# Will this change to a Trainium2 kernel pass its check?

The kernel runs 3 model parts in a row (siglip, confl, internlm) on the 8 cores of one Trainium2 chip. It is written with Tile and Bass and kept as a source tree under src/, which a build step joins into one file. The check builds it, runs it in the instruction-level simulator with the race detector on, and compares the outputs with a reference. The source before the change passes.

## The change

~~~diff
--- a/src/common/plan.py
+++ b/src/common/plan.py
@@ -39,8 +39,9 @@
                 ("csq", F, 128, 2, 4), ("ctot", F, 128, 2, 4), ("cstall", F, 128, 8, 8), ("cn", BF, 128, 4, 128))
     yield chain(68288, 70336, ("inverse", BF, 128, 3, 128))
     yield chain(67776, 86272, ("it1", F, 128, 256), ("it2", F, 128, 128), ("rot", F, 128, 128), ("prod", F, 128, 256), ("vT", BF, 128, 128),
-                ("vN", BF, 128, 128), ("qI", BF, 128, 128, 2), ("sT", F, 128, 256), ("im", F, 128, 4), ("isum", F, 128, 8),
-                ("iP", F, 128, 2, 128), ("iPb", BF, 128, 2, 128), ("idiag", BF, 128, 2, 128), ("iPT", BF, 128, 128, 2), ("mixI", BF, 128, 2, 128), ("y2o", BF, 128, 256))
+                ("vN", BF, 128, 128), ("qI", BF, 128, 128, 2), ("sT", F, 128, 256), ("im", F, 128, 6), ("isum", F, 128, 10),
+                ("iP", F, 128, 2, 128), ("iPb", BF, 128, 2, 128), ("idiag", BF, 128, 2, 128), ("iPT", BF, 128, 128, 2), ("mixI", BF, 128, 2, 128), ("y2o", BF, 128, 256),
+                ("rms1", F, 128, 1), ("rms", F, 128, 1), ("rscale", F, 128, 1))
 def weights():
     yield chain(86272, 94464, ("normS", BF, 128, 2, 288), ("normL", BF, 128, 10, 256))
     yield chain(94880, 128480, ("sw_qkv", BF, 128, 3, 9, 144), ("sw_o", BF, 128, 2, 1152), ("sw_up", BF, 128, 9, 538), ("sw_down", BF, 128, 5, 1152))
--- a/src/common/sems.py
+++ b/src/common/sems.py
@@ -3,10 +3,10 @@
 vec_in1 vec_in2 vec_in3 qk_pe qk_dve qk_act v_pe
 v_act v_dve res_pe h1_act h1_dve vec_in cst_dve vec_pe vec_dve rot_pe rot_dve
 rot_act tab_pe tab_dve norm_in row_in glu_pe glu_act glu_dve cv_pe cv_dve cv_tr
-cv_act sent sent0 norm_in2 y2_pe y2_act kt_pe kt_act il_pe il_dve il_act il_sq fold_dve il_fold
+cv_act sent sent0 il_rms norm_in2 y2_pe y2_act kt_pe kt_act il_pe il_dve il_act il_sq fold_dve il_fold
 fold_pe fold_w fold_k hand_pe y_dve""".split()
 HALVES = ["own_pe", "own_dve", "own_act", "res_in"]
-REMOTE = ["gat0", "gat1", "sct00", "sct01", "sct10", "sct11", "conv", "yout0", "yout1", "yout2", "last", "free", "hello"]
+REMOTE = ["gat0", "gat1", "sct00", "sct01", "sct10", "sct11", "conv", "yout0", "yout1", "yout2", "last", "free", "hello", "rms"]
 class Sems:
     def __init__(self, tc):
         for n in LOCAL:
--- a/src/internlm/mix.py
+++ b/src/internlm/mix.py
@@ -1,4 +1,4 @@
-from src.common import exchange, outputs
+from src.common import exchange, mlp, outputs
 from src.common.exchange import ARRIVE
 from src.common.warm import warm
 from src.internlm import plan
@@ -6,10 +6,11 @@
 BANKS = (7, 4)
 OUT = 0
 def residual(nc, a, s):
-    nc.tensor.wait_ge(s.il_dve, 1)
-    nc.tensor.matmul(a.f32(6, 256), a["perm"][:, :], a["y1_1"][:, :], start=True, stop=True).then_inc(s.y2_pe, 1)
+    mlp.free(nc, s, 2)
+    nc.tensor.wait_ge(s.y_dve, 3)
+    nc.tensor.matmul(a.f32(2, 256), a["perm"][:, :], a["y1_1"][:, :], start=True, stop=True).then_inc(s.y2_pe, 1)
     nc.scalar.wait_ge(s.y2_pe, 1)
-    nc.scalar.copy(a["y2"][:, :], a.f32(6, 256)).then_inc(s.y2_act, 1)
+    nc.scalar.copy(a["y2"][:, :], a.f32(2, 256)).then_inc(s.y2_act, 1)
 def columns(a):
     return a["recv1"][:, 0:1, 0:256]
 def scatter(nc, a, s):
--- a/src/internlm/scores.py
+++ b/src/internlm/scores.py
@@ -1,4 +1,5 @@
 from concourse import mybir
+from src.common.exchange import ARRIVE
 from src.internlm.config import B, SCALE
 ALU = mybir.AluOpType
 ACT = mybir.ActivationFunctionType
@@ -31,17 +32,22 @@
     return a.bank[1][:, 256:258]
 def softmax(nc, a, s, gap):
     v, sc = a.f32(3, 256).rearrange("p (g s) -> p g s", g=2), nc.scalar
-    d, m, sn, t = nc.vector, a["im"], fresh(a), a["isum"]
+    d, m, t, r, scale = nc.vector, a["im"], a["isum"], a["rms"][:, 0:1], a["rscale"][:, 0:1]
+    sn = m[:, 4:6]
+    d.wait_ge(s.rms, ARRIVE)
+    d.tensor_scalar(scale, r, SCALE, None, ALU.mult)
+    d.wait_ge(s.il_pe, 5)
+    d.tensor_scalar(sn, fresh(a), r, None, ALU.mult)
     d.wait_ge(s.il_pe, 8)
     d.tensor_reduce(m[:, 0:2], v, AX.X, ALU.max)
     d.drain()
     d.tensor_tensor(m[:, 0:2], m[:, 0:2], sn, ALU.max)
     d.drain()
-    d.tensor_scalar(m[:, 2:4], m[:, 0:2], -SCALE, None, ALU.mult).then_inc(s.il_dve, 1)
+    d.tensor_scalar(m[:, 2:4], m[:, 0:2], scale, -1.0, ALU.mult, ALU.mult).then_inc(s.il_dve, 1)
     sc.wait_ge(s.il_dve, 4)
     for g in range(2):
-        sc.activation(a["iP"][:, g, :], v[:, g, :], ACT.Exp, bias=m[:, 2 + g : 3 + g], scale=SCALE, accum_out=t[:, g : g + 1])
-        x = sc.activation(t[:, 2 + g : 3 + g], sn[:, g : g + 1], ACT.Exp, bias=m[:, 2 + g : 3 + g], scale=SCALE)
+        sc.activation(a["iP"][:, g, :], v[:, g, :], ACT.Exp, bias=m[:, 2 + g : 3 + g], scale=scale, accum_out=t[:, g : g + 1])
+        x = sc.activation(t[:, 2 + g : 3 + g], sn[:, g : g + 1], ACT.Exp, bias=m[:, 2 + g : 3 + g], scale=scale)
     x.then_inc(s.il_act, 1)
     gap()
     d.wait_ge(s.il_act, 4)
@@ -52,8 +58,10 @@
     for g in range(2):
         x = d.tensor_scalar(a["iPb"][:, g, :], a["iP"][:, g, :], t[:, 6 + g : 7 + g], None, ALU.mult)
     x.then_inc(s.il_dve, 1)
+    d.tensor_scalar(t[:, 8:10], t[:, 2:4], r, None, ALU.mult)
+    d.drain()
     for g in range(2):
-        d.tensor_scalar(a["idiag"][:, g, :], a["ident"][:, :], t[:, 2 + g : 3 + g], t[:, 6 + g : 7 + g], ALU.mult, ALU.mult)
+        d.tensor_scalar(a["idiag"][:, g, :], a["ident"][:, :], t[:, 8 + g : 9 + g], t[:, 6 + g : 7 + g], ALU.mult, ALU.mult)
     nc.tensor.wait_ge(s.il_dve, 5)
     pt = a.b16(4, 256)
     for g in range(2):
--- a/src/internlm/spread.py
+++ b/src/internlm/spread.py
@@ -4,24 +4,24 @@
 from src.internlm.config import EPS
 ALU = mybir.AluOpType
 BANK = 6
-def square(nc, a, s):
+def turn(nc, a, s):
     v, y, tmp = nc.vector, a["y1_1"][:, :], a["tmp1"][:, 0:256]
     v.drain()
+    v.transpose(a["hsend1"][:, 0:256].rearrange("p (c t) -> p c t", c=8), y.rearrange("p (q c) -> p c q", c=8)).then_inc(s.il_dve, 1)
     v.tensor_tensor_reduce(tmp, y, y, 1.0, 0.0, ALU.mult, ALU.add, a["mv"][:, 1, 0:1]).then_inc(s.il_sq, 1)
-def average(nc, a, s, own_done):
+def launch(nc, a, s):
+    nc.gpsimd.wait_ge(s.il_dve, 1)
+    exchange.gather(nc, s, a["hall1"][:, :, 0:256], a["hsend1"][:, 0:256], s.gat[1])
+    nc.gpsimd.wait_ge(s.il_rms, 1)
+    nc.gpsimd.remote_dma_broadcast_einops(a["rms"][:, :], a["rms1"][16:32, :], remote_sem=s.rms, local_sem=s.sent, repeat="R i f -> S (R i) f")
+def average(nc, a, s):
     nc.tensor.wait_ge(s.il_sq, 1)
-    nc.tensor.wait_ge(s.own_dve[1], own_done)
     nc.tensor.matmul(a.f32(BANK, 1), a["gsum"][:, :], a["mv"][:, 1, 0:1], start=True, stop=True).then_inc(s.il_pe, 1)
-def normalize(nc, a, s):
-    v, tot, xn = nc.vector, a["tot"][:, 1, :], a["xn1"][:, 0:256]
+def factor(nc, a, s):
+    v, tot = nc.vector, a["tot"][:, 1, :]
     v.wait_ge(s.il_pe, 1)
     v.tensor_scalar(tot[:, 1:2], a.f32(BANK, 1), -1.0 / 256, -EPS, ALU.mult, ALU.add)
     r = rsqrt1(v, tot[:, 1:2], a["nw"][:, 1, :])
     v.drain()
-    v.tensor_scalar(xn, a["y1_1"][:, :], r, None, ALU.mult)
-    v.drain()
-    v.transpose(a["hsend1"][:, 0:256].rearrange("p (c t) -> p c t", c=8), xn.rearrange("p (q c) -> p c q", c=8)).then_inc(s.il_dve, 1)
-def launch(nc, a, s):
-    nc.gpsimd.wait_ge(s.il_dve, 1)
-    exchange.gather(nc, s, a["hall1"][:, :, 0:256], a["hsend1"][:, 0:256], s.gat[1])
+    v.tensor_copy(a["rms1"][:, :], r).then_inc(s.il_rms, 1)
 
--- a/src/prologue.py
+++ b/src/prologue.py
@@ -4,7 +4,7 @@
 from src.internlm import plan as iplan
 from src.siglip import entry, qkv
 from src.siglip import plan as splan
-def first(nc, a, s, stream, ins, vs, vc, vt):
+def first(nc, a, s, stream, ins, vs, vc, vt, rows):
     pid = nc.scalar.partition_id()
     entry.load(nc, a, s, ins, pid)
     splan.vectors(vs, ins)
@@ -12,6 +12,7 @@
     splan.load(nc, a, stream, ins)
     consts.make(nc, a, s)
     exchange.prepare(nc, s)
+    cplan.norm_rows(nc, s, ins, rows)
     cplan.vectors(vc, vt, ins)
     iplan.vectors(vc, vt, ins)
     cplan.vectors_pid(vc, ins, pid)
@@ -28,11 +29,10 @@
     nc.scalar.wait_ge(s.vec_pe, 1)
     nc.scalar.copy(a["biasA"][:, :], ps[:, 0:9])
     nc.scalar.copy(a["gainA"][:, :], ps[:, 9:18]).then_inc(s.col_act, 1)
-def small(nc, a, s, stream, ins, rows):
+def small(nc, a, s, stream, ins):
     for eng in (nc.scalar, nc.gpsimd):
         eng.wait_ge(s.gat[1], ARRIVE)
     splan.load_norm(nc, a, s, ins)
-    cplan.norm_rows(nc, s, ins, rows)
     splan.load_rows(nc, a, stream, ins)
     cplan.load_rows(nc, a, stream, ins)
 def bulk(nc, a, s, stream, ins, rows, pid):
--- a/src/schedule.py
+++ b/src/schedule.py
@@ -119,12 +119,13 @@
     def last_norm():
         own.average(nc, a, s, 1, 5)
         chain.final(nc, a, s, 1, 5)
-        spread.square(nc, a, s)
-    def last_spread():
-        spread.average(nc, a, s, 13)
-        spread.normalize(nc, a, s)
+        spread.turn(nc, a, s)
+    def last_factor():
+        spread.average(nc, a, s)
+        spread.factor(nc, a, s)
     rest = []
-    down2(1, 0, {0: last_norm, 2: last_spread}, rest)
+    last_norm()
+    down2(1, 0, {2: last_factor}, rest)
     spread.launch(nc, a, s)
     key(7)
     mix.residual(nc, a, s)
@@ -140,11 +141,8 @@
     iqkv.rotate(nc, a, s)
     scores.cached(nc, a, s, lambda: (own.seed(nc, a, s, 0, 5, 256), own.total(nc, a, s, 0, 5, 256)))
     scores.softmax(nc, a, s, lambda: own.add(nc, a, s, 0, 5, 256, 0.5))
-    own.rows(nc, a, s, 0, own.place(a, 0, 5, 256))
     outputs.arrived(nc.scalar, s.yout1, 1)
     nc.scalar.nop().then_inc(s.fin1, 1)
-    own.average(nc, a, s, 0, 5)
-    chain.final(nc, a, s, 0, 5)
 def run(tc, ins, outs):
     nc = tc.nc
     ins = {n: t[(slice(None),) * len(t.shape)] for n, t in ins.items()}
@@ -158,22 +156,25 @@
     norms = nc.dram_tensor("norms", [10, 1024], BF)
     done = {(s.fin, 1): [full[0][:, :]], (s.fin1, 1): [full[2][:, :]], (s.fin3, 1): [full[1][:, :]], (s.fin2, 1): a.listed(None, range(8)) + [norms[:, :]]}
     with tc.tile_critical(name="layers", done=done):
-        pid = prologue.first(nc, a, s, stream, ins, vs, vc, vt)
+        pid = prologue.first(nc, a, s, stream, ins, vs, vc, vt, norms[:, :])
         start.run(nc, a, s, stream, a["vecS"][:, vs.col["b_q"] :], lambda: prologue.first_columns(nc, a, s, vs), lambda: prologue.columns(nc, a, s, vs, vt, vc),
-                  lambda: prologue.small(nc, a, s, stream, ins, norms[:, :]))
+                  lambda: prologue.small(nc, a, s, stream, ins))
         prologue.bulk(nc, a, s, stream, ins, norms[:, :], pid)
         blocks(nc, a, s, stream, vs, vc, full)
         tail(nc, a, s, full)
+        mix.values(nc, a, s, stream)
+        mix.gather(nc, a, s)
+        own.rows(nc, a, s, 0, own.place(a, 0, 5, 256))
+        own.average(nc, a, s, 0, 5)
+        chain.final(nc, a, s, 0, 5)
         nc.gpsimd.wait_ge(s.y_dve, 4)
         outputs.send(nc, s, s.yout2, (full[1], a["y1_0"][:, :], 0))
-        mix.values(nc, a, s, stream)
         outputs.arrived(nc.scalar, s.yout2, 1)
         nc.scalar.nop().then_inc(s.fin3, 1)
-        mix.gather(nc, a, s)
         mix.project(nc, a, s, stream, 7)
         outputs.arrived(nc.sync, s.yout0, 2)
         nc.sync.nop().then_inc(s.fin, 1)
-        nc.gpsimd.wait_ge(s.sent, 16 * (1 + 24 + 15 + 1))
+        nc.gpsimd.wait_ge(s.sent, 16 * (1 + 24 + 15 + 2))
         nc.gpsimd.wait_ge(s.sent0, outputs.ENGINES.bit_count() * 5)
         nc.gpsimd.wait_ge(s.hello, 16)
         outputs.arrived(nc.gpsimd, s.last, 1)
~~~

## Review

The diff rewrites softmax in src/internlm/scores.py: it scales by a received factor rms and reads the fresh score after il_pe reaches 5. This look, from that hunk, asks which instructions produce fresh(a), which bank they write, and which increments of il_pe, il_dve and il_act stand in this file.

~~~text
$ cat -n src/internlm/scores.py | sed -n '1,75p'
1	from concourse import mybir
2	from src.internlm.config import B, SCALE
3	ALU = mybir.AluOpType
4	ACT = mybir.ActivationFunctionType
5	AX = mybir.AxisListType
6	LATE = 96
7	def cached(nc, a, s, hook):
8	    t, ps = nc.tensor, a.f32(2, 256)
9	    out = ps.rearrange("p (g b) -> p b g", g=2)
10	    t.wait_ge(s.il_dve, 2)
11	    for b in range(B):
12	        if b == LATE:
13	            t.wait_ge(s.il_dve, 3)
14	            for g in range(2):
15	                x = t.matmul(fresh(a)[:, g : g + 1], a["prod"][:, g * B : g * B + B], a["ones"][:, 0:1], start=True, stop=True, skip_group_check=True)
16	            x.then_inc(s.il_pe, 1)
17	        x = t.matmul(out[:, b, :], a["kTc"][:, b, :], a["qI"][:, b, :], start=b == 0, stop=b == B - 1, skip_group_check=True)
18	    x.then_inc(s.il_pe, 1)
19	    nc.scalar.wait_ge(s.il_pe, 6)
20	    nc.scalar.copy(a["sT"][:, :], ps).then_inc(s.il_act, 1)
21	    t.wait_ge(s.il_act, 1)
22	    t.transpose(a.b16(6, B), a["vT"][:, :], a["ident"][:, :]).then_inc(s.il_pe, 1)
23	    nc.scalar.wait_ge(s.il_pe, 7)
24	    nc.scalar.copy(a["vN"][:, :], a.b16(6, B)).then_inc(s.il_act, 1)
25	    t.wait_ge(s.il_act, 2)
26	    for g in range(2):
27	        x = t.transpose(a.f32(3, 256)[:, g * 128 : g * 128 + 128], a["sT"][:, g * 128 : g * 128 + 128], a["ident32"][:, :])
28	    x.then_inc(s.il_pe, 1)
29	    hook()
30	def fresh(a):
31	    return a.bank[1][:, 256:258]
32	def softmax(nc, a, s, gap):
33	    v, sc = a.f32(3, 256).rearrange("p (g s) -> p g s", g=2), nc.scalar
34	    d, m, sn, t = nc.vector, a["im"], fresh(a), a["isum"]
35	    d.wait_ge(s.il_pe, 8)
36	    d.tensor_reduce(m[:, 0:2], v, AX.X, ALU.max)
37	    d.drain()
38	    d.tensor_tensor(m[:, 0:2], m[:, 0:2], sn, ALU.max)
39	    d.drain()
40	    d.tensor_scalar(m[:, 2:4], m[:, 0:2], -SCALE, None, ALU.mult).then_inc(s.il_dve, 1)
41	    sc.wait_ge(s.il_dve, 4)
42	    for g in range(2):
43	        sc.activation(a["iP"][:, g, :], v[:, g, :], ACT.Exp, bias=m[:, 2 + g : 3 + g], scale=SCALE, accum_out=t[:, g : g + 1])
44	        x = sc.activation(t[:, 2 + g : 3 + g], sn[:, g : g + 1], ACT.Exp, bias=m[:, 2 + g : 3 + g], scale=SCALE)
45	    x.then_inc(s.il_act, 1)
46	    gap()
47	    d.wait_ge(s.il_act, 4)
48	    d.tensor_tensor(t[:, 4:6], t[:, 0:2], t[:, 2:4], ALU.add)
49	    d.drain()
50	    d.reciprocal(t[:, 6:8], t[:, 4:6])
51	    d.drain()
52	    for g in range(2):
53	        x = d.tensor_scalar(a["iPb"][:, g, :], a["iP"][:, g, :], t[:, 6 + g : 7 + g], None, ALU.mult)
54	    x.then_inc(s.il_dve, 1)
55	    for g in range(2):
56	        d.tensor_scalar(a["idiag"][:, g, :], a["ident"][:, :], t[:, 2 + g : 3 + g], t[:, 6 + g : 7 + g], ALU.mult, ALU.mult)
57	    nc.tensor.wait_ge(s.il_dve, 5)
58	    pt = a.b16(4, 256)
59	    for g in range(2):
60	        x = nc.tensor.transpose(pt[:, g * 128 : g * 128 + 128], a["iPb"][:, g, :], a["ident"][:, :])
61	    x.then_inc(s.il_pe, 1)
62	    d.wait_ge(s.il_pe, 9)
63	    d.tensor_copy(a["iPT"][:, :, :], pt.rearrange("p (g b) -> p b g", g=2)).then_inc(s.il_dve, 1)
~~~

Fresh(a) is bank 1 columns 256 to 258, written under il_pe's first increment inside cached (lines 12 to 16); lines 18, 22, 28 then lead to il_pe 8. The diff moves last_norm ahead of down2 in src/schedule.py and puts last_factor in place of last_spread: what stands before and after them?

~~~text
$ cat -n src/schedule.py | sed -n '74,153p'
74	    outputs.send(nc, s, s.yout0, *((full[0], a[f"y0_{h}"][:, :], h) for h in range(2)))
75	    attn.run(nc, a, s, stream, 8, 4, (32, 28, 4), 3)
76	    table(nc, a, ACT.Sigmoid, 3)
77	    go(0, 3, 2)
78	    out(0, 3)
79	    key(2)
80	    keep(0, 3)
81	    got(1, 3, 1.0, True)
82	    go(1, 3, 2)
83	    out(1, 3)
84	    keep(1, 3)
85	    for b in range(4):
86	        mlp.free(nc, s, b)
87	    warm(nc, a, 5, 2)
88	    conv.glu(nc, a, s, stream, 0, 5, C1)
89	    warm(nc, a, 4, 2)
90	    conv.glu(nc, a, s, stream, 1, 5, C1)
91	    table(nc, a, ACT.Silu, 4)
92	    nc.tensor.wait_ge(s.kt_act, 6)
93	    conv.taps(nc, a, s)
94	    iqkv.angles(nc, a)
95	    for c in (3, 4):
96	        keys.chunk(nc, a, s, stream, c, (2, 3))
97	    for h in range(2):
98	        own.seed(nc, a, s, h, 4, 256)
99	    nc.tensor.wait_ge(s.kt_act, 10)
100	    conv.norm(nc, a, s, C1)
101	    for j, h in enumerate((1, 0)):
102	        conv.project(nc, a, s, stream, h, (40 + 4 * j, 32 + 2 * j, 8 + 2 * j), {})
103	    nc.tensor.wait_ge(s.cv_dve, 4)
104	    for h in (1, 0):
105	        got(h, 4, 1.0, True)
106	        go(h, 4, 3)
107	        out(h, 4)
108	        for c in (5, 6) if h else ():
109	            key(c)
110	        keep(h, 4)
111	    up2 = lambda j, h, hooks: ff.up(nc, a, s, stream, h, "f2", 18 + 4 * j, 6, C("b_f2up"), cplan.F2UP, hooks)
112	    down2 = lambda j, h, hooks, later=None: ff.down(nc, a, s, stream, h, "f2", 18 + 4 * j, (48 + 4 * j, 36 + 4 * j, 12), cplan.F2DOWN, hooks, later)
113	    for t in range(2):
114	        iqkv.fold(nc, a, s, stream, C(f"ilm_g{t}"), t)
115	    up2(0, 1, {})
116	    down2(0, 1, {})
117	    own.seed(nc, a, s, 1, 5, 256)
118	    up2(1, 0, {2: lambda: got(1, 5, 0.5, True)})
119	    def last_norm():
120	        own.average(nc, a, s, 1, 5)
121	        chain.final(nc, a, s, 1, 5)
122	        spread.square(nc, a, s)
123	    def last_spread():
124	        spread.average(nc, a, s, 13)
125	        spread.normalize(nc, a, s)
126	    rest = []
127	    down2(1, 0, {0: last_norm, 2: last_spread}, rest)
128	    spread.launch(nc, a, s)
129	    key(7)
130	    mix.residual(nc, a, s)
131	    nc.gpsimd.wait_ge(s.gat[1], ARRIVE * 7)
132	    for send in rest:
133	        send()
134	    mix.scatter(nc, a, s)
135	    warm(nc, a, 20, 0)
136	def tail(nc, a, s, full):
137	    outputs.send(nc, s, s.yout1, (full[2], a["y1_1"][:, :], 0))
138	    table(nc, a, ACT.Exp, 5)
139	    iqkv.project(nc, a, s, 7)
140	    iqkv.rotate(nc, a, s)
141	    scores.cached(nc, a, s, lambda: (own.seed(nc, a, s, 0, 5, 256), own.total(nc, a, s, 0, 5, 256)))
142	    scores.softmax(nc, a, s, lambda: own.add(nc, a, s, 0, 5, 256, 0.5))
143	    own.rows(nc, a, s, 0, own.place(a, 0, 5, 256))
144	    outputs.arrived(nc.scalar, s.yout1, 1)
145	    nc.scalar.nop().then_inc(s.fin1, 1)
146	    own.average(nc, a, s, 0, 5)
147	    chain.final(nc, a, s, 0, 5)
148	def run(tc, ins, outs):
149	    nc = tc.nc
150	    ins = {n: t[(slice(None),) * len(t.shape)] for n, t in ins.items()}
151	    a = Arena(nc, plan.SLAB)
152	    for table in plan.tables():
153	        a.place(table)
~~~

The diff calls mlp.free(nc, s, 2) in residual of src/internlm/mix.py and moves the residual matmul from bank 6 to bank 2. This look, from that hunk, asks what mlp.free waits for, which banks the MLP uses, and who increments the semaphore it waits on.

~~~text
$ cat -n src/common/mlp.py | sed -n '1,80p'
1	from concourse import mybir
2	from src.common import exchange, tokens
3	from src.common.exchange import ARRIVE
4	ACT = mybir.ActivationFunctionType
5	def up(nc, a, s, h, n, K, w, sizes, func, bias, arrived, loaded, hooks):
6	    t, hall, hid = nc.tensor, a[f"hall{h}"], a[f"hid{h}"]
7	    t.wait_ge(s.gat[h], ARRIVE * arrived)
8	    t.wait_ge(*loaded)
9	    for m, rows in enumerate(sizes):
10	        ps = a.f32((n + m) % 2, 256)
11	        free(nc, s, (n + m) % 2)
12	        if n + m > 1:
13	            t.wait_ge(s.up_act, n + m - 1)
14	        for c in range(K):
15	            i = t.matmul(ps[0:rows, :], w(c, m), tokens.half(hall, c), start=c == 0, stop=c == K - 1)
16	        i.then_inc(s.up_pe, 1)
17	        nc.scalar.wait_ge(s.up_pe, n + m + 1)
18	        nc.scalar.activation(hid[0:rows, m, :], ps[0:rows, :], func, bias=bias(m)[0:rows, 0:1]).then_inc(s.up_act, 1)
19	        hooks.get(m, lambda: None)()
20	def pieces(D):
21	    return [(u, lo, min(512, D - lo)) for u in range(2) for lo in range(0, D, 512)]
22	def free(nc, s, bank):
23	    if bank in s.pieces:
24	        nc.tensor.wait_ge(*s.pieces.pop(bank))
25	def steps(nc, a, s, h, n, D, lhs, sizes, w, ready, loaded, dve=(), later=None, banks=(2, 3)):
26	    t, part, count = nc.tensor, a[f"part{h}"], len(pieces(D)) // 2
27	    def copied(q):
28	        mine = sum(p in dve for p in range(q))
29	        return n[1] + q - mine, n[2] + mine
30	    def step(q, u, lo, cols):
31	        if q == 0:
32	            t.wait_ge(*loaded)
33	        bank = banks[(n[0] + q) % len(banks)]
34	        free(nc, s, bank)
35	        ps, on_dve = a.f32(bank, cols), q in dve
36	        s.pieces[bank] = (s.dn_dve, copied(q + 1)[1]) if on_dve else (s.dn_act, copied(q + 1)[0])
37	        for m, rows in enumerate(sizes):
38	            if q == 0 or (u == 1 and lo == 0):
39	                t.wait_ge(*ready[m] if q == 0 else ready[-1])
40	            i = t.matmul(ps, lhs(m, u), w[0:rows, m, lo : lo + cols], start=m == 0, stop=m == len(sizes) - 1)
41	        i.then_inc(s.dn_pe, 1)
42	        eng = nc.vector if on_dve else nc.scalar
43	        eng.wait_ge(s.dn_pe, n[0] + q + 1)
44	        out = part[:, u, lo : lo + cols]
45	        (eng.tensor_copy(out, ps) if on_dve else eng.copy(out, ps)).then_inc(s.dn_dve if on_dve else s.dn_act, 1)
46	        if q % count == count - 1:
47	            send = lambda: scatter(nc, a, s, h, u, D, copied(q + 1))
48	            send() if later is None else later.append(send)
49	    return [lambda q=q, p=p: step(q, *p) for q, p in enumerate(pieces(D))]
50	def down(todo, hooks):
51	    for q, step in enumerate(todo):
52	        step()
53	        hooks.get(q, lambda: None)()
54	def scatter(nc, a, s, h, u, D, copies):
55	    nc.gpsimd.wait_ge(s.dn_act, copies[0])
56	    nc.gpsimd.wait_ge(s.dn_dve, copies[1])
57	    exchange.scatter(nc, s, a[f"recv{h}"][:, u : u + 1, 0:D], a[f"part{h}"][:, u : u + 1, 0:D], s.sct[h][u])
~~~

Lines 22 to 24 of mlp.py pop a recorded wait per bank, and line 36 records the copy count for each down step; schedule.py line 129 calls key(7) before mix.residual. This look, from the diff's semaphores and tiles, asks who increments or waits on y_dve, il_dve, il_pe, y2_act, y2_pe, il_sq and own_dve, and who uses hsend1, y1_1, xn1.

~~~text
$ grep -rnE 'y_dve|il_dve|s\.il_pe|y2_act|y2_pe|il_sq|own_dve|il_act|"perm"|"y2"|xn1|"xn|hsend|y1_1|norm_in2|gsum|s\.sent\b|s\.gat' src
src/prologue.py:33:        eng.wait_ge(s.gat[1], ARRIVE)
src/prologue.py:42:    wait(s.gat[1], 1)
src/prologue.py:48:    wait(s.gat[1], 2)
src/prologue.py:59:    wait(s.gat[1], 4)
src/prologue.py:65:    wait(s.gat[1], 5)
src/prologue.py:72:    wait(s.gat[0], 6)
src/prologue.py:77:    wait(s.gat[1], 7)
src/schedule.py:131:    nc.gpsimd.wait_ge(s.gat[1], ARRIVE * 7)
src/schedule.py:137:    outputs.send(nc, s, s.yout1, (full[2], a["y1_1"][:, :], 0))
src/schedule.py:167:        nc.gpsimd.wait_ge(s.y_dve, 4)
src/schedule.py:176:        nc.gpsimd.wait_ge(s.sent, 16 * (1 + 24 + 15 + 1))
src/internlm/mix.py:9:    nc.tensor.wait_ge(s.il_dve, 1)
src/internlm/mix.py:10:    nc.tensor.matmul(a.f32(6, 256), a["perm"][:, :], a["y1_1"][:, :], start=True, stop=True).then_inc(s.y2_pe, 1)
src/internlm/mix.py:11:    nc.scalar.wait_ge(s.y2_pe, 1)
src/internlm/mix.py:12:    nc.scalar.copy(a["y2"][:, :], a.f32(6, 256)).then_inc(s.y2_act, 1)
src/internlm/mix.py:16:    nc.gpsimd.wait_ge(s.y2_act, 1)
src/internlm/mix.py:17:    exchange.scatter(nc, s, columns(a), a["y2"][:, :].unsqueeze(1), s.free)
src/internlm/mix.py:20:    t.wait_ge(s.il_dve, 6)
src/internlm/mix.py:21:    t.wait_ge(s.il_act, 3)
src/internlm/mix.py:31:        x.then_inc(s.il_pe, 1)
src/internlm/mix.py:32:        nc.vector.wait_ge(s.il_pe, 10 + half)
src/internlm/mix.py:33:        nc.vector.tensor_copy(a["mixI"][:, :, mine], ps.rearrange("p (g b) -> p g b", g=2)).then_inc(s.il_dve, 1)
src/internlm/mix.py:35:    nc.gpsimd.wait_ge(s.il_dve, 8)
src/internlm/mix.py:36:    exchange.gather(nc, s, a["hall0"][:, :, 0:256], a["mixI"][:, :, :].rearrange("p g b -> p (g b)"), s.gat[0])
src/internlm/mix.py:43:    t.wait_ge(s.gat[0], ARRIVE * arrived)
src/internlm/mix.py:47:    x.then_inc(s.il_pe, 1)
src/internlm/mix.py:48:    nc.vector.wait_ge(s.il_pe, 12)
src/internlm/mix.py:49:    nc.vector.tensor_copy(a["y2o"][:, :], ps).then_inc(s.il_dve, 1)
src/internlm/mix.py:50:    nc.gpsimd.wait_ge(s.il_dve, 9)
src/internlm/spread.py:8:    v, y, tmp = nc.vector, a["y1_1"][:, :], a["tmp1"][:, 0:256]
src/internlm/spread.py:10:    v.tensor_tensor_reduce(tmp, y, y, 1.0, 0.0, ALU.mult, ALU.add, a["mv"][:, 1, 0:1]).then_inc(s.il_sq, 1)
src/internlm/spread.py:12:    nc.tensor.wait_ge(s.il_sq, 1)
src/internlm/spread.py:13:    nc.tensor.wait_ge(s.own_dve[1], own_done)
src/internlm/spread.py:14:    nc.tensor.matmul(a.f32(BANK, 1), a["gsum"][:, :], a["mv"][:, 1, 0:1], start=True, stop=True).then_inc(s.il_pe, 1)
src/internlm/spread.py:16:    v, tot, xn = nc.vector, a["tot"][:, 1, :], a["xn1"][:, 0:256]
src/internlm/spread.py:17:    v.wait_ge(s.il_pe, 1)
src/internlm/spread.py:21:    v.tensor_scalar(xn, a["y1_1"][:, :], r, None, ALU.mult)
src/internlm/spread.py:23:    v.transpose(a["hsend1"][:, 0:256].rearrange("p (c t) -> p c t", c=8), xn.rearrange("p (q c) -> p c q", c=8)).then_inc(s.il_dve, 1)
src/internlm/spread.py:25:    nc.gpsimd.wait_ge(s.il_dve, 1)
src/internlm/spread.py:26:    exchange.gather(nc, s, a["hall1"][:, :, 0:256], a["hsend1"][:, 0:256], s.gat[1])
(106 lines in all)
~~~

The diff adds rms1, rms, rscale and larger im and isum to a chain in src/common/plan.py. This look asks where these tiles and their neighbours lie, and what dtype y1_1, hsend1, hall1 and xn1 have.

~~~text
$ cat -n src/common/plan.py | sed -n '1,80p'
1	from concourse import mybir
2	BF, F = mybir.dt.bfloat16, mybir.dt.float32
3	SLAB = 208896
4	def chain(o, end, *items):
5	    out = {}
6	    for name, dtype, *shape in items:
7	        n = 4 if dtype == F else 2
8	        for s in shape[1:]:
9	            n *= s
10	        out[name] = (o, shape, dtype)
11	        o += -(-n // 32) * 32
12	    assert o <= end, (items[0][0], o, end)
13	    return out
14	def constants():
15	    yield chain(0, 2176, ("ident", BF, 128, 128), ("sel", BF, 128, 2, 32), ("gsum", F, 128, 128), ("selg", BF, 4, 128),
16	                ("perm", BF, 128, 128), ("fold", F, 128, 32), ("ident32", F, 128, 128), ("junk", F, 128, 8), ("ones", F, 128, 1))
17	    yield chain(208352, 208896, ("ones1", F, 1, 128), ("eps", F, 1, 2, 2))
18	    yield chain(2176, 11072, ("biasA", BF, 128, 9), ("gainA", F, 128, 9), ("vecS", F, 128, 64),
19	                ("vecC", F, 128, 64), ("taps", F, 128, 17), ("brow", BF, 4, 8, 288), ("qkvb", F, 128, 6))
20	def owner():
21	    both = lambda name, dtype, n: ((name + "0", dtype, 128, n), (name + "1", dtype, 128, n))
22	    yield chain(11072, 22528, ("xown", F, 128, 2, 288), *both("xn", BF, 288), *both("tmp", F, 288),
23	                *both("hsend", BF, 288), ("st", F, 128, 2, 6), ("mv", F, 128, 2, 2), ("tot", F, 128, 2, 4), ("nw", F, 128, 2, 8),
24	                *both("y0_", BF, 288), *both("y1_", BF, 256), ("y2", BF, 128, 256),
25	                ("selh", BF, 128, 2, 32), ("selgh", BF, 4, 128))
26	def exchange():
27	    both = lambda name, *shape: ((name + "0", BF, *shape), (name + "1", BF, *shape))
28	    yield chain(22528, 55296, *both("hall", 128, 8, 288), *both("part", 128, 2, 1152), *both("recv", 128, 2, 1152), *both("hid", 128, 5, 256))
29	    yield chain(50176, 55296, ("y2all", BF, 128, 8, 256))
30	    yield chain(31744, 40960, ("h1", BF, 128, 9, 512))
31	    yield chain(50176, 55296, ("x64", BF, 64, 1152))
32	def scratch():
33	    yield chain(55296, 67776, ("qT", BF, 128, 2, 512), ("kT", BF, 128, 2, 512), ("V", BF, 128, 4, 144), ("P", BF, 128, 3, 512),
34	                ("PT", BF, 128, 2, 512), ("mixT", BF, 128, 2, 512), ("sm", F, 128, 4, 4))
35	    yield chain(55296, 67776, ("rowS", BF, 1, 5632))
36	    yield chain(67776, 86272, ("cs", BF, 128, 2, 4, 32), ("cexp", BF, 128, 8, 128), ("cosT", BF, 128, 512), ("sinT", BF, 128, 512),
37	                ("swap", BF, 128, 128), ("diag", BF, 128, 15, 128), ("uT", BF, 128, 526), ("qraw", BF, 128, 512), ("kraw", BF, 128, 512),
38	                ("vraw", BF, 128, 2, 256), ("rt", F, 128, 2, 256), ("sig", F, 128, 2, 256), ("cst", F, 128, 4, 6), ("cmv", F, 128, 4, 2),
39	                ("csq", F, 128, 2, 4), ("ctot", F, 128, 2, 4), ("cstall", F, 128, 8, 8), ("cn", BF, 128, 4, 128))
40	    yield chain(68288, 70336, ("inverse", BF, 128, 3, 128))
41	    yield chain(67776, 86272, ("it1", F, 128, 256), ("it2", F, 128, 128), ("rot", F, 128, 128), ("prod", F, 128, 256), ("vT", BF, 128, 128),
42	                ("vN", BF, 128, 128), ("qI", BF, 128, 128, 2), ("sT", F, 128, 256), ("im", F, 128, 4), ("isum", F, 128, 8),
43	                ("iP", F, 128, 2, 128), ("iPb", BF, 128, 2, 128), ("idiag", BF, 128, 2, 128), ("iPT", BF, 128, 128, 2), ("mixI", BF, 128, 2, 128), ("y2o", BF, 128, 256))
44	def weights():
45	    yield chain(86272, 94464, ("normS", BF, 128, 2, 288), ("normL", BF, 128, 10, 256))
46	    yield chain(94880, 128480, ("sw_qkv", BF, 128, 3, 9, 144), ("sw_o", BF, 128, 2, 1152), ("sw_up", BF, 128, 9, 538), ("sw_down", BF, 128, 5, 1152))
47	    yield chain(94464, 102656, ("v0", BF, 128, 32, 128))
48	    yield chain(102656, 110848, ("v1", BF, 128, 32, 128))
49	    yield chain(112096, 128480, ("v2", BF, 128, 32, 128), ("v3", BF, 128, 32, 128))
50	    yield chain(128480, 175584, ("cw_f1up", BF, 128, 8, 512), ("cw_f1down", BF, 128, 4, 1024), ("cw_qkv", BF, 128, 3, 8, 128), ("cw_o", BF, 128, 1, 1024),
51	                ("cw_pw1", BF, 128, 2, 8, 128), ("cw_pw2", BF, 128, 1, 1024), ("cw_f2up", BF, 128, 8, 512), ("cw_f2down", BF, 128, 4, 1024))
52	    yield chain(128480, 144864, ("iw_q", BF, 128, 16, 256), ("iw_k", BF, 128, 16, 128), ("iw_v", BF, 128, 16, 128))
53	    yield chain(144864, 153056, ("iw_o", BF, 128, 16, 256))
54	    yield chain(175584, SLAB, ("kTc", BF, 128, 128, 128))
55	    yield chain(191968, 208352, ("rowT", BF, 1, 2048), ("sg_qkv", BF, 128, 3, 9, 144))
56	    yield chain(175584, 191968, ("rowC", BF, 1, 4096))
57	def tables():
58	    for part in (constants, owner, exchange, scratch, weights):
59	        yield from part()
~~~

The plan puts rms1, rms and rscale behind y2o in the overlay that also holds uT; the grep listed no y_dve writer, so that stays open. Hazards: uT overlap, banks 1, 2 and 6, hall and recv overwrites, sent and norm_in counts, row 16:32 choice, and loads gated on gather 7. Which loads wait at prologue lines 42 to 77, and where does norm_rows stand?

~~~text
$ cat -n src/prologue.py | sed -n '1,80p'
1	from src.common import consts, exchange, vectors
2	from src.common.exchange import ARRIVE
3	from src.confl import plan as cplan
4	from src.internlm import plan as iplan
5	from src.siglip import entry, qkv
6	from src.siglip import plan as splan
7	def first(nc, a, s, stream, ins, vs, vc, vt):
8	    pid = nc.scalar.partition_id()
9	    entry.load(nc, a, s, ins, pid)
10	    splan.vectors(vs, ins)
11	    vectors.load(nc.sync, vs, a["rowS"], s.vec_in, slice(splan.FIRST))
12	    splan.load(nc, a, stream, ins)
13	    consts.make(nc, a, s)
14	    exchange.prepare(nc, s)
15	    cplan.vectors(vc, vt, ins)
16	    iplan.vectors(vc, vt, ins)
17	    cplan.vectors_pid(vc, ins, pid)
18	    vectors.load(nc.sync, vs, a["rowS"], s.vec_in1, slice(splan.FIRST, None))
19	    vectors.load(nc.sync, vt, a["rowT"], s.vec_in3)
20	    vectors.load(nc.sync, vc, a["rowC"], s.vec_in2, slice(-cplan.PIDS))
21	    vectors.load(nc.scalar, vc, a["rowC"], s.vec_in2, slice(-cplan.PIDS, None))
22	    here = nc.sync.partition_id()
23	    nc.tensor.wait_ge(s.con_dve, 1)
24	    return here
25	def first_columns(nc, a, s, vs):
26	    ps = a.f32(7, vs.w)
27	    vectors.columns(nc, a, vs, a["rowS"], ps, (s.vec_in, 16 * splan.FIRST), s.vec_pe, slice(0, 18))
28	    nc.scalar.wait_ge(s.vec_pe, 1)
29	    nc.scalar.copy(a["biasA"][:, :], ps[:, 0:9])
30	    nc.scalar.copy(a["gainA"][:, :], ps[:, 9:18]).then_inc(s.col_act, 1)
31	def small(nc, a, s, stream, ins, rows):
32	    for eng in (nc.scalar, nc.gpsimd):
33	        eng.wait_ge(s.gat[1], ARRIVE)
34	    splan.load_norm(nc, a, s, ins)
35	    cplan.norm_rows(nc, s, ins, rows)
36	    splan.load_rows(nc, a, stream, ins)
37	    cplan.load_rows(nc, a, stream, ins)
38	def bulk(nc, a, s, stream, ins, rows, pid):
39	    wait = lambda sem, n: nc.sync.wait_ge(sem, ARRIVE * n)
40	    keys = lambda *r: iplan.keys(nc.sync, a, stream, ins, range(*r))
41	    values = lambda *r: iplan.values(nc.sync, a, stream, ins, *r)
42	    wait(s.gat[1], 1)
43	    splan.load_rest(nc, a, s, stream, ins)
44	    cplan.load_first(nc, a, stream, ins)
45	    nc.sync.wait_ge(s.vec_pe, 4)
46	    wait(s.sct[1][1], 1)
47	    keys(0, 1)
48	    wait(s.gat[1], 2)
49	    cplan.norms(nc, a, s, rows)
50	    wait(s.sct[0][1], 2)
51	    keys(1, 3)
52	    cplan.load(nc, a, stream, ins, cplan.WO)
53	    wait(s.sct[1][1], 2)
54	    cplan.load(nc, a, stream, ins, cplan.WQ)
55	    keys(3, 4)
56	    wait(s.sct[0][1], 3)
57	    keys(4, 6)
58	    cplan.load(nc, a, stream, ins, cplan.PW2)
59	    wait(s.gat[1], 4)
60	    cplan.load_gated(nc, a, s, ins, pid)
61	    iplan.weights(nc.sync, a, stream, ins)
62	    values(0, 1)
63	    wait(s.sct[1][1], 4)
64	    keys(6, 7)
65	    wait(s.gat[1], 5)
66	    cplan.load_last(nc.sync, a, stream, ins, cplan.F2UP)
67	    keys(7, 8)
68	    wait(s.conv, 1)
69	    cplan.load_last(nc.sync, a, stream, ins, cplan.F2DOWN)
70	    wait(s.sct[1][1], 5)
71	    iplan.last(nc.sync, a, stream, ins)
72	    wait(s.gat[0], 6)
73	    values(1, 2)
74	    wait(s.sct[1][1], 6)
75	    for c in (2, 3, 4):
76	        values(c, c + 1)
77	    wait(s.gat[1], 7)
78	    values(5, 6)
79	    values(6, 8)
80	def columns(nc, a, s, vs, vt, vc):
~~~

Prologue lines 77 to 79 release values(5,6) and values(6,8) on gat[1] 7, and in the changed spread that gather waits for il_dve 1, which turn raises ahead of down2; norm_rows moves ahead of the vector loads of lines 18 to 21. From iplan in that file: into which addresses do values 5 to 8 land, and are those bytes still weights that down2 reads?

~~~text
$ cat -n src/internlm/plan.py | sed -n '1,70p'
1	KEY = range(40, 48)
2	VAL = {first: 50 + first for first in range(7)}
3	W = range(60, 66)
4	WO = 66
5	KB, KQ, VB = 16, 8, 32
6	def vectors(vec, row, ins):
7	    for t in range(2):
8	        vec.add(f"ilm_g{t}", ins["internlm_g_a"][1024 * t : 1024 * t + 1024], 8)
9	    for n in ("cos", "sin"):
10	        row.add(n, ins[f"internlm_{n}"][0, :], starts=(0, 64))
11	def keys(eng, a, stream, ins, chunks):
12	    src = ins["internlm_k_past"].rearrange("(c b) k (q r) e -> c (b k q) (r e)", b=KB, q=KQ)
13	    for c in chunks:
14	        stream.load(eng, KEY[c], a["kTc"][:, KB * c : KB * c + KB, :].rearrange("p b e -> p (b e)"), src[c, :, :])
15	def values(eng, a, stream, ins, first, end):
16	    src = ins["internlm_v_past"].rearrange("b k s e -> s (b k) e")
17	    c, lo = divmod(KB * first, VB)
18	    n = KB * (end - first)
19	    stream.load(eng, VAL[first], a[f"v{c}"][:, lo : lo + n, :], src[:, KB * first : KB * end, :])
20	def weights(eng, a, stream, ins):
21	    for i, n in enumerate("qkv"):
22	        for t in range(2):
23	            src = ins[f"internlm_w_{n}"][1024 * t : 1024 * t + 1024, :].rearrange("(p c) n -> p c n", c=8)
24	            stream.load(eng, W[2 * i + t], a[f"iw_{n}"][:, 8 * t : 8 * t + 8, :], src)
25	def last(eng, a, stream, ins):
26	    stream.load(eng, WO, a["iw_o"][:, :, :], ins["internlm_w_o"].rearrange("(k p) n -> p k n", p=128))
~~~

By these lines, values(5, 6) land in v2 and values(6, 8) in v3. This look asks, from the diff's rms, where the gather, broadcast, ARRIVE and sent definitions stand, which banks the own, place and total steps name, and who increments own_dve.

~~~text
$ grep -rnE 'def norm_rows|def norms|norm_in|row_in|ARRIVE =|broadcast_einops|sent|REMOTE|def place|def total|f"y_dve|y_dve|BANK|key = |own_dve|tokens\.|def rows|keys\.chunk|il_dve, [12]\b|"gsum"' src/common
src/common/outputs.py:14:            nc.gpsimd.remote_dma(out, src, remote_sem=sem, local_sem=s.sent0, pid=to.pnc, routing_id=to.rid, dma_engine_mask=ENGINES)
src/common/outputs.py:21:        nc.gpsimd.remote_dma(every[:, rank, :], src, remote_sem=sem, local_sem=s.sent0, pid=to.pnc, routing_id=to.rid, dma_engine_mask=ENGINES)
src/common/arena.py:5:BANKS = 8
src/common/arena.py:12:        self.bank = [nc.alloc_psum_tensor(f"bank{i}", [128, 512], F32) for i in range(BANKS)]
src/common/arena.py:13:    def place(self, table):
src/common/mlp.py:15:            i = t.matmul(ps[0:rows, :], w(c, m), tokens.half(hall, c), start=c == 0, stop=c == K - 1)
src/common/consts.py:7:    ident, sel, gsum, selg, perm, fold = (a[n] for n in ("ident", "sel", "gsum", "selg", "perm", "fold"))
src/common/plan.py:15:    yield chain(0, 2176, ("ident", BF, 128, 128), ("sel", BF, 128, 2, 32), ("gsum", F, 128, 128), ("selg", BF, 4, 128),
src/common/own.py:6:BANK = 5
src/common/own.py:10:def place(a, h, k, W):
src/common/own.py:11:    return a.f32(BANK + h, W) if k in DIRECT[h] else a["xown"][:, h, 0:W]
src/common/own.py:15:    return a.bank[BANK + h][:, 500:502]
src/common/own.py:19:    t, ps, direct = nc.tensor, a.f32(BANK + h, W), k in DIRECT[h]
src/common/own.py:20:    t.wait_ge(s.own_dve[h], 2 * k + 2)
src/common/own.py:26:def total(nc, a, s, h, k, W):
src/common/own.py:27:    t, ps, recv, sel = nc.tensor, a.f32(BANK + h, W), a[f"recv{h}"], ones(a, h, k)[0]
src/common/own.py:38:        v.scalar_tensor_tensor(x, a.f32(BANK + h, W), factor, x, ALU.mult, ALU.add)
src/common/own.py:43:def rows(nc, a, s, h, x):
src/common/own.py:49:    v.scalar_tensor_tensor(mv[:, 1:2], mv[:, 0:1], mv[:, 0:1], mv[:, 1:2], ALU.mult, ALU.add).then_inc(s.own_dve[h], 1)
src/common/own.py:51:    nc.tensor.wait_ge(s.own_dve[h], 2 * k + 3)
src/common/own.py:52:    nc.tensor.matmul(stat(a, h), a["gsum"][:, :], a["mv"][:, h, :], start=False, stop=True, skip_group_check=True).then_inc(s.own_pe[h], 1)
src/common/own.py:68:    v.transpose(a[f"hsend{h}"][:, 0:W].rearrange("p (c t) -> p c t", c=K), xn.rearrange("p (q c) -> p c q", c=K)).then_inc(s.own_dve[h], 1)
src/common/own.py:70:    nc.scalar.wait_ge(s.own_dve[h], 2 * k + 4)
src/common/own.py:73:    nc.gpsimd.wait_ge(s.own_dve[h], 2 * k + 4)
src/common/exchange.py:1:ARRIVE = 16
src/common/exchange.py:3:    return nc.gpsimd.remote_dma_broadcast_einops(out, src, remote_sem=sem, local_sem=s.sent, repeat="R p f -> S p R f")
src/common/exchange.py:5:    return nc.gpsimd.remote_dma_broadcast_einops(out, src, remote_sem=sem, local_sem=s.sent, rearrange="R (S i) u f -> S (R i) u f")
src/common/exchange.py:7:    nc.gpsimd.remote_sem_update_broadcast(s.hello, s.sent, release=[])
src/common/sems.py:5:rot_act tab_pe tab_dve norm_in row_in glu_pe glu_act glu_dve cv_pe cv_dve cv_tr
src/common/sems.py:6:cv_act sent sent0 norm_in2 y2_pe y2_act kt_pe kt_act il_pe il_dve il_act il_sq fold_dve il_fold
src/common/sems.py:7:fold_pe fold_w fold_k hand_pe y_dve""".split()
src/common/sems.py:8:HALVES = ["own_pe", "own_dve", "own_act", "res_in"]
src/common/sems.py:9:REMOTE = ["gat0", "gat1", "sct00", "sct01", "sct10", "sct11", "conv", "yout0", "yout1", "yout2", "last", "free", "hello"]
src/common/sems.py:16:        for n in REMOTE:
~~~

Values 5 to 8 land in v2 and v3, which sit over sw_ weights, not the cw_ weights that down2 reads; own.py names bank 5 plus half, so half 1 is bank 6. Bank 2 is also written by cached in scores.py after il_dve 2. Who raises il_dve 2 in iqkv, and after which Scalar steps?

~~~text
$ cat -n src/internlm/iqkv.py | sed -n '1,80p'
cat: src/internlm/iqkv.py: No such file or directory
~~~

The iqkv lines decide the il_dve 2 order. This look, from key(7) standing between down2 and residual in schedule.py, asks which banks the key steps use, whether they pop the record of bank 2 through mlp.free, and which copies and counts kt_pe and kt_act guard.

~~~text
$ grep -rnE 'keys\.chunk|key = |def key|kt_act|kt_pe|free\(|s\.pieces|def chunk|def warm|a\.f32\(2|f32\(bank|banks' src
src/schedule.py:23:    key = lambda c: keys.chunk(nc, a, s, stream, c, (4, 7))
src/schedule.py:65:    nc.tensor.wait_ge(s.kt_act, 4)
src/schedule.py:86:        mlp.free(nc, s, b)
src/schedule.py:92:    nc.tensor.wait_ge(s.kt_act, 6)
src/schedule.py:96:        keys.chunk(nc, a, s, stream, c, (2, 3))
src/schedule.py:99:    nc.tensor.wait_ge(s.kt_act, 10)
src/internlm/mix.py:23:        ps, mine = a.f32(bank, 2 * n), slice(half * n, half * n + n)
src/internlm/plan.py:11:def keys(eng, a, stream, ins, chunks):
src/internlm/scores.py:8:    t, ps = nc.tensor, a.f32(2, 256)
src/internlm/qkv.py:25:    t.wait_ge(s.kt_act, 16)
src/internlm/keys.py:4:def chunk(nc, a, s, stream, c, banks):
src/internlm/keys.py:9:        ps, n = a.b16(banks[i]), 2 * c + i
src/internlm/keys.py:10:        mlp.free(nc, s, banks[i])
src/internlm/keys.py:12:            t.wait_ge(s.kt_act, n - 1)
src/internlm/keys.py:16:        x.then_inc(s.kt_pe, 1)
src/internlm/keys.py:17:    nc.scalar.wait_ge(s.kt_pe, 2 * c + 2)
src/internlm/keys.py:19:        src = a.b16(banks[i]).rearrange("p (r b q) -> p b q r", r=GROUP, b=plan.KB)
src/internlm/keys.py:20:        nc.scalar.copy(turned[:, :, :, GROUP * i : GROUP * i + GROUP], src).then_inc(s.kt_act, 1)
src/common/warm.py:1:def warm(nc, a, n, bank):
src/common/warm.py:4:        nc.tensor.matmul(a.f32(bank), a["ident"][:, :], zeros, start=True, stop=True, skip_group_check=True)
src/common/arena.py:19:    def listed(self, names, banks, without=()):
src/common/arena.py:21:        return [self.t[n][(slice(None),) * len(self.t[n].shape)] for n in names] + [self.bank[b][:, :] for b in banks]
src/common/mlp.py:11:        free(nc, s, (n + m) % 2)
src/common/mlp.py:22:def free(nc, s, bank):
src/common/mlp.py:23:    if bank in s.pieces:
src/common/mlp.py:24:        nc.tensor.wait_ge(*s.pieces.pop(bank))
src/common/mlp.py:25:def steps(nc, a, s, h, n, D, lhs, sizes, w, ready, loaded, dve=(), later=None, banks=(2, 3)):
src/common/mlp.py:33:        bank = banks[(n[0] + q) % len(banks)]
src/common/mlp.py:34:        free(nc, s, bank)
src/common/mlp.py:35:        ps, on_dve = a.f32(bank, cols), q in dve
src/common/mlp.py:36:        s.pieces[bank] = (s.dn_dve, copied(q + 1)[1]) if on_dve else (s.dn_act, copied(q + 1)[0])
src/common/sems.py:6:cv_act sent sent0 norm_in2 y2_pe y2_act kt_pe kt_act il_pe il_dve il_act il_sq fold_dve il_fold
src/confl/attn.py:23:    return mlp.steps(nc, a, s, h, pieces, D, lhs, [128], a["cw_o"], [(s.at_x, outs + 2 * h + 2)], stream.at(plan.WO), (1, 3), banks=(2, 3, 0, 1))
src/confl/conv.py:65:    mlp.down(mlp.steps(nc, a, s, h, pieces, D, lhs, [128], a["cw_pw2"], [(s.cv_act, 2 - h)], stream.at(plan.PW2), (1, 3), banks=CV), hooks)
src/confl/qkv.py:29:        mlp.free(nc, s, SWAP[i])
src/confl/qkv.py:39:    mlp.free(nc, s, VT[h])
src/siglip/attn.py:31:    return mlp.steps(nc, a, s, h, (6 * h, 4 * h, 2 * h), D, lhs, [128, 128], a["sw_o"], ready, stream.at(plan.WO), (1, 4), banks=(2, 3, 0, 1))
src/siglip/qkv.py:38:def keys(nc, a, s, h, parts):
~~~

The key lambda at schedule.py line 23 uses banks 4 and 7, so it leaves bank 2's record for residual; the iqkv file name was wrong, and the grep points to src/internlm/qkv.py line 25. Still open: which Scalar steps precede il_dve 2 there?

~~~text
$ cat -n src/internlm/qkv.py | sed -n '1,80p'
1	from concourse import mybir
2	from src.common import tokens
3	from src.common.exchange import ARRIVE
4	from src.internlm import plan
5	from src.internlm.config import B, K
6	ALU = mybir.AluOpType
7	OUT = ((0, 0), (0, B), (1, 0), (7, 0))
8	HALF = (slice(0, 64), slice(64, 128))
9	def fold(nc, a, s, stream, gains, t):
10	    v = nc.vector
11	    for i in range(3):
12	        v.wait_ge(*stream.at(plan.W[2 * i + t]))
13	    t and v.drain()
14	    for part in (a["iw_q"], a["iw_k"], a["iw_v"]):
15	        for c in range(K):
16	            w, g = part[:, c, :], gains[:, c : c + 1]
17	            if t:
18	                x = v.scalar_tensor_tensor(w, part[:, K + c, :], g, w, ALU.mult, ALU.add)
19	            else:
20	                x = v.tensor_scalar(w, w, g, None, ALU.mult)
21	    x.then_inc(s.il_fold, 1)
22	def project(nc, a, s, arrived):
23	    t = nc.tensor
24	    t.wait_ge(s.il_fold, 2)
25	    t.wait_ge(s.kt_act, 16)
26	    t.wait_ge(s.gat[1], ARRIVE * arrived)
27	    for m, (bank, lo) in enumerate(OUT):
28	        part, first = ((a["iw_q"], 0), (a["iw_q"], B), (a["iw_k"], 0), (a["iw_v"], 0))[m]
29	        for c in range(K):
30	            w = part[:, c, first : first + B]
31	            x = t.matmul(a.bank[bank][:, lo : lo + B], w, tokens.tile(a["hall1"], c, 1), start=c == 0, stop=c == K - 1)
32	        m and x.then_inc(s.il_pe, 1)
33	    nc.scalar.wait_ge(s.il_pe, 4)
34	    nc.scalar.copy(a["vT"][:, :], a.f32(7, B)).then_inc(s.il_act, 1)
35	def angles(nc, a):
36	    nc.vector.tensor_scalar(a["taps"][HALF[1], 16:17], a["taps"][HALF[1], 16:17], -1.0, None, ALU.mult)
37	def turn(nc, a, ps, tmp, out):
38	    v, cos, sin = nc.vector, a["taps"][:, 15:16], a["taps"][:, 16:17]
39	    for z in range(2):
40	        v.tensor_scalar(tmp[HALF[z], :], ps[HALF[1 - z], :], sin[HALF[1 - z], :], None, ALU.mult)
41	    v.drain()
42	    return v.scalar_tensor_tensor(out, ps, cos, tmp, ALU.mult, ALU.add)
43	def rotate(nc, a, s):
44	    v = nc.vector
45	    q = a["qI"][:, :, :].rearrange("p b g -> p g b")
46	    by_group = lambda t: t.rearrange("p (g b) -> p g b", g=2)
47	    v.wait_ge(s.il_pe, 2)
48	    turn(nc, a, by_group(a.f32(0, 2 * B)), by_group(a["it1"][:, :]), q).then_inc(s.il_dve, 1)
49	    v.wait_ge(s.il_pe, 3)
50	    turn(nc, a, a.f32(1, B), a["it2"][:, 0:B], a["rot"][:, :])
51	    v.drain()
52	    k = a["rot"][:, :].unsqueeze(1).broadcast_to([128, 2, B])
53	    v.tensor_tensor(by_group(a["prod"][:, :]), q, k, ALU.mult).then_inc(s.il_dve, 1)
~~~

The qkv lines show il_dve 2 comes from Vector after il_pe 2, with kt_act 16 from the key copies on Scalar behind it; Tensor waits only on il_fold 2, kt_act 16 and gat[1] in project. They do not show why rows 16 to 32 were chosen. Does any other wait tie y2_act to Tensor, and where are table, y_dve, norm_in and row_in handled?

~~~text
$ grep -rnE 'y2_act|y2_pe|def table|def norm_rows|norm_in|row_in|y_dve|il_fold|def warm|tab_|s\.free\b|fold_pe|norm_rows|def norms' src
src/prologue.py:35:    cplan.norm_rows(nc, s, ins, rows)
src/schedule.py:54:    nc.tensor.wait_ge(s.tab_dve, 3)
src/schedule.py:167:        nc.gpsimd.wait_ge(s.y_dve, 4)
src/internlm/mix.py:10:    nc.tensor.matmul(a.f32(6, 256), a["perm"][:, :], a["y1_1"][:, :], start=True, stop=True).then_inc(s.y2_pe, 1)
src/internlm/mix.py:11:    nc.scalar.wait_ge(s.y2_pe, 1)
src/internlm/mix.py:12:    nc.scalar.copy(a["y2"][:, :], a.f32(6, 256)).then_inc(s.y2_act, 1)
src/internlm/mix.py:16:    nc.gpsimd.wait_ge(s.y2_act, 1)
src/internlm/mix.py:17:    exchange.scatter(nc, s, columns(a), a["y2"][:, :].unsqueeze(1), s.free)
src/internlm/mix.py:40:    t.wait_ge(s.free, ARRIVE)
src/internlm/qkv.py:21:    x.then_inc(s.il_fold, 1)
src/internlm/qkv.py:24:    t.wait_ge(s.il_fold, 2)
src/common/warm.py:1:def warm(nc, a, n, bank):
src/common/warm.py:5:def table(nc, a, func, i):
src/common/plan.py:57:def tables():
src/common/sems.py:5:rot_act tab_pe tab_dve norm_in row_in glu_pe glu_act glu_dve cv_pe cv_dve cv_tr
src/common/sems.py:6:cv_act sent sent0 norm_in2 y2_pe y2_act kt_pe kt_act il_pe il_dve il_act il_sq fold_dve il_fold
src/common/sems.py:7:fold_pe fold_w fold_k hand_pe y_dve""".split()
src/confl/chain.py:14:    v.tensor_tensor(y[:, :], ps, x[:, 0:Ws], own.ALU.add).then_inc(s.y_dve, 1)
src/confl/chain.py:15:    t.wait_ge(s.y_dve, h + 1)
src/confl/chain.py:33:    v.scalar_tensor_tensor(a[f"y1_{h}"][:, :], tmp, r, bias, own.ALU.mult, own.ALU.add).then_inc(s.y_dve, 1)
src/confl/tables.py:14:    x.then_inc(s.tab_dve, 1)
src/confl/tables.py:21:    v.memset(a["uT"][:, :], 0.0).then_inc(s.tab_dve, 1)
src/confl/tables.py:24:    t.wait_ge(s.tab_dve, 1)
src/confl/tables.py:27:    x.then_inc(s.tab_pe, 1)
src/confl/tables.py:28:    v.wait_ge(s.tab_pe, 1)
src/confl/tables.py:31:    x.then_inc(s.tab_dve, 1)
src/confl/tables.py:35:    nc.vector.wait_ge(s.norm_in2, 64)
src/confl/plan.py:40:def norm_rows(nc, s, ins, rows):
src/confl/plan.py:43:            nc.gpsimd.dma_start(out=rows[2 * i + j, :], in_=ins["confl_" + ("g_", "b_")[j] + n]).then_inc(s.row_in, 16)
src/confl/plan.py:44:def norms(nc, a, s, rows):
src/confl/plan.py:45:    nc.sync.wait_ge(s.row_in, 160)
src/confl/plan.py:48:        nc.sync.dma_start(out=a["normL"][32 * g : 32 * g + 32, :, :], in_=src).then_inc(s.norm_in2, 16)
src/siglip/chain.py:7:    nc.vector.wait_ge(s.norm_in, 128)
src/siglip/plan.py:24:        spread(nc.gpsimd, a["normS"][:, i, :], ins[f"siglip_{n}"], s.norm_in)
src/siglip/qkv.py:23:    part == 2 and x.then_inc(s.fold_pe, 1)
src/siglip/qkv.py:36:    nc.vector.wait_ge(s.fold_pe, 1)
~~~

The grep showed one wait on y2_act in src/, at mix.py line 16 on GpSimd; Tensor has none. The choice of rows 16 to 32 and hence the rms values stay open. Bank 2's overwrite in cached is therefore weighed most. Does the check report the Scalar read of bank 2 against the later Tensor write as unordered?

## Verdict

1. The change gathers y1_1 without the rms factor, after an il_dve 1 that turn raises ahead of down2, sends the factor later, and moves the residual product from bank 6 to bank 2.
2. Entry to bank 2 is guarded: mlp.py lines 22-24 and 36 wait for the copy of the last down step that used bank 2; key(7) uses banks 4 and 7 (schedule.py line 23). y_dve 3 is chain.py line 14 for two halves plus line 33.
3. Exit is not guarded. Scalar reads the bank into y2 (mix.py line 12). Tensor next writes bank 2 at scores.py line 17, after il_dve 2. Vector raises that at qkv.py line 48 after il_pe 2. Project's waits, il_fold 2, kt_act 16 and gat[1] 7 (qkv.py lines 24-26), also do not follow the y2 copy: key(7) stands before residual, and launch before it.
4. Before, bank 6 was rewritten at scores.py line 22 after il_act 1, which the vT copy on Scalar (qkv.py line 34) raises behind the y2 copy. The grep shows y2_act awaited on GpSimd alone; s.free is awaited only at mix.py line 40, later.
5. Other hazards: norm_rows uses row_in, awaited at 160 (confl/plan.py line 45), so moving it earlier likely holds. Values 5-8 fall in v2 and v3, over sw_ weights, likely dead. The uT overlap with rms, the sent total and rows 16:32 remain open.
6. Step 3 weighs most: an unordered overwrite of bank 2.

Forecast: data race.

## The check

~~~text
tile_stack_siglip_confl_internlm.py: 41 modules, 1582 lines
E   concourse.bass_interp.WorkerRaceCondition: Worker process crashed during simulation: 1 (exit code 1), 2 (exit code 1), 3 (exit code 1), 4 (exit code 1), 5 (exit code 1), 6 (exit code 1), 7 (exit code 1), 8 (exit code 1)
E   Worker 1 raised bass_rust.PsumBankConflict: PSUM bank conflict (core 0): PE WRITE(bank2) and the earlier Activation READ(bank2) both use PSUM bank 2, partitions 0-31, and nothing orders them: the earlier instruction is Activation instruction #170 and engine PE is only synchronized with Activation instructions through #169. Two engines may not access one 2048-byte PSUM bank within the same 32-partition quadrant at the same time, reads included and whether or not their bytes overlap (here partitions 0-127 on Activation and 0-127 on PE): the bank is one single-ported RAM per partition and the hardware does not arbitrate. On trn2 the NEFF runs to completion and NRT reports TRAINIUM_NC_ERROR_TYPE_PSUM_COLLISION (NRT_EXEC_COMPLETED_WITH_ERR, code 1004), a colliding read can return corrupted data and a colliding Activation or DVE write is mostly dropped; measured for every pairing of a PE write, an Activation read or write and a DVE read or write in one block, clean across quadrants and across banks. Order the two with a semaphore wait, or put them on different banks. (neuron-cc's sched
E   Prior Instruction I-3533 : ACT TensorCopy wait:S[y2_pe]>=1 out=[dt.bfloat16@timed_kernel/y2_127_set:[[256, 128], [1, 256]]] in=[dt.float32@bank2_set:[[512, 128], [1, 256]]]  update:S[y2_act]++1 layer=timed_kernel
E   Current Instruction I-3872 :  PE Matmult wait:S[il_dve]>=2 out=[dt.float32@bank2_set:[[512, 128], [128, 2]]] in=[dt.bfloat16@timed_kernel/qI_174_set:[[256, 128], [1, 2]], dt.bfloat16@timed_kernel/kTc_209_set:[[16384, 128], [1, 128]]] start_tensor_calc=True stop_tensor_calc=False tile_size=(128, 128) tile_position=(0, 0)  layer=timed_kernel
E   Prior READ AP: PhysicalAccessPattern(ap=[[512, 128], [1, 256]], offset=0, dtype=dt.float32, dynamic_ap_info=None, memref='bank2', memsetref='bank2_set', shape_register=None, bass_ap=None)
E   Current WRITE AP: PhysicalAccessPattern(ap=[[512, 128], [128, 2]], offset=0, dtype=dt.float32, dynamic_ap_info=None, memref='bank2', memsetref='bank2_set', shape_register=None, bass_ap=None)
E   Prior Instruction Traceback:
E     File "test_sim_stack_siglip_confl_internlm.py", line 1161, in test_tile_stack_siglip_confl_internlm
E       _rtest()
E     File "test_sim_stack_siglip_confl_internlm.py", line 867, in test_tile_stack_siglip_confl_internlm
E       _ret = tile_stack_siglip_confl_internlm_kernel(tc, ins, outs)
E     File "src/main.py:6, in tile_stack_siglip_confl_internlm_kernel
E       schedule__run(tc, ins, outs)
E     File "src/schedule.py:163, in schedule__run
E       schedule__blocks(nc, a, s, stream, vs, vc, full)
E     File "src/schedule.py:131, in schedule__blocks
E       internlm_mix__residual(nc, a, s)
E     File "src/internlm/mix.py:13, in internlm_mix__residual
E       nc.scalar.copy(a["y2"][:, :], a.f32(2, 256)).then_inc(s.y2_act, 1)
E   Current Instruction Traceback:
E     File "test_sim_stack_siglip_confl_internlm.py", line 1161, in test_tile_stack_siglip_confl_internlm
E       _rtest()
E     File "test_sim_stack_siglip_confl_internlm.py", line 867, in test_tile_stack_siglip_confl_internlm
E       _ret = tile_stack_siglip_confl_internlm_kernel(tc, ins, outs)
E     File "src/main.py:6, in tile_stack_siglip_confl_internlm_kernel
E       schedule__run(tc, ins, outs)
E     File "src/schedule.py:164, in schedule__run
E       schedule__tail(nc, a, s, full)
E     File "src/schedule.py:142, in schedule__tail
E       internlm_scores__cached(nc, a, s, lambda: (common_own__seed(nc, a, s, 0, 5, 256), common_own__total(nc, a, s, 0, 5, 256)))
E     File "src/internlm/scores.py:18, in internlm_scores__cached
E       x = t.matmul(out[:, b, :], a["kTc"][:, b, :], a["qI"][:, b, :], start=b == 0, stop=b == internlm_config__B - 1, skip_group_check=True)
E   (The other workers' errors are in this exception's `raised`, and on stderr.)
1 failed
~~~

## Finding the cause

The check names a PSUM conflict on bank 2: the y2 copy on Scalar at mix.py line 13 and the Tensor write at scores.py line 18, nothing ordering them. This look, from that traceback, asks for the exact residual lines, and whether later steps in mix.py name bank 3, the bank that cached rewrites after il_act 2.

~~~text
$ cat -n src/internlm/mix.py | sed -n '1,54p'
1	from src.common import exchange, mlp, outputs
2	from src.common.exchange import ARRIVE
3	from src.common.warm import warm
4	from src.internlm import plan
5	from src.internlm.config import B
6	BANKS = (7, 4)
7	OUT = 0
8	def residual(nc, a, s):
9	    mlp.free(nc, s, 2)
10	    nc.tensor.wait_ge(s.y_dve, 3)
11	    nc.tensor.matmul(a.f32(2, 256), a["perm"][:, :], a["y1_1"][:, :], start=True, stop=True).then_inc(s.y2_pe, 1)
12	    nc.scalar.wait_ge(s.y2_pe, 1)
13	    nc.scalar.copy(a["y2"][:, :], a.f32(2, 256)).then_inc(s.y2_act, 1)
14	def columns(a):
15	    return a["recv1"][:, 0:1, 0:256]
16	def scatter(nc, a, s):
17	    nc.gpsimd.wait_ge(s.y2_act, 1)
18	    exchange.scatter(nc, s, columns(a), a["y2"][:, :].unsqueeze(1), s.free)
19	def values(nc, a, s, stream):
20	    t, n = nc.tensor, B // 2
21	    t.wait_ge(s.il_dve, 6)
22	    t.wait_ge(s.il_act, 3)
23	    for half, bank in enumerate(BANKS):
24	        ps, mine = a.f32(bank, 2 * n), slice(half * n, half * n + n)
25	        out = ps.rearrange("p (g b) -> p b g", g=2)
26	        t.matmul(ps.rearrange("p (g b) -> p g b", g=2), a["vN"][:, :], a["idiag"][:, :, mine], start=True, stop=False, skip_group_check=True)
27	        for b in range(B)[mine]:
28	            part, c = divmod(b, plan.VB)
29	            if b % plan.KB == 0 and b // plan.KB in plan.VAL:
30	                t.wait_ge(*stream.at(plan.VAL[b // plan.KB]))
31	            x = t.matmul(out[:, b - half * n, :], a[f"v{part}"][:, c, :], a["iPT"][:, b, :], start=False, stop=b % n == n - 1, skip_group_check=True)
32	        x.then_inc(s.il_pe, 1)
33	        nc.vector.wait_ge(s.il_pe, 10 + half)
34	        nc.vector.tensor_copy(a["mixI"][:, :, mine], ps.rearrange("p (g b) -> p g b", g=2)).then_inc(s.il_dve, 1)
35	def gather(nc, a, s):
36	    nc.gpsimd.wait_ge(s.il_dve, 8)
37	    exchange.gather(nc, s, a["hall0"][:, :, 0:256], a["mixI"][:, :, :].rearrange("p g b -> p (g b)"), s.gat[0])
38	def project(nc, a, s, stream, arrived):
39	    t, ps = nc.tensor, a.f32(OUT, 256)
40	    t.wait_ge(*stream.at(plan.WO))
41	    t.wait_ge(s.free, ARRIVE)
42	    t.matmul(ps, a["ident"][:, :], columns(a)[:, 0, :], start=True, stop=False, skip_group_check=True)
43	    warm(nc, a, 10, 1)
44	    t.wait_ge(s.gat[0], ARRIVE * arrived)
45	    for k in range(16):
46	        r, g = divmod(k, 2)
47	        x = t.matmul(ps, a["hall0"][:, r, g * 128 : g * 128 + 128], a["iw_o"][:, k, :], start=False, stop=k == 15, skip_group_check=True)
48	    x.then_inc(s.il_pe, 1)
49	    nc.vector.wait_ge(s.il_pe, 12)
50	    nc.vector.tensor_copy(a["y2o"][:, :], ps).then_inc(s.il_dve, 1)
51	    nc.gpsimd.wait_ge(s.il_dve, 9)
52	    outputs.send_columns(nc, s, a["y2all"], a["y2o"][:, :], s.last)
~~~

Residual uses bank 2 at mix.py lines 9, 11 and 13, and no later step in that file names bank 3. Bank 3's own next writer on the Tensor engine is scores.py's sT transposes, after il_act 2, which stands behind the y2 copy on Scalar. Does the kernel pass with residual on bank 3?

The message names PE WRITE(bank2) against Activation READ(bank2): the y2 copy at mix.py line 13 and the matmul of scores.cached at scores.py line 18. The change moved residual from bank 6 to bank 2, with mlp.free covering the entry. The exit has no guard: Tensor passes il_fold 2, kt_act 16, gat[1] 7 and il_dve 2, and none of these follows the y2 copy on Scalar, which raises y2_act for GpSimd alone. Bank 6 was rewritten in cached after il_act 1, behind the y2 copy on the Scalar queue. Bank 3 has the same protection: down2 records its last copy for mlp.free, and cached rewrites it only after il_act 2, which Scalar raises after the y2 copy.

~~~diff
--- a/src/internlm/mix.py
+++ b/src/internlm/mix.py
@@ -6,11 +6,11 @@
 BANKS = (7, 4)
 OUT = 0
 def residual(nc, a, s):
-    mlp.free(nc, s, 2)
+    mlp.free(nc, s, 3)
     nc.tensor.wait_ge(s.y_dve, 3)
-    nc.tensor.matmul(a.f32(2, 256), a["perm"][:, :], a["y1_1"][:, :], start=True, stop=True).then_inc(s.y2_pe, 1)
+    nc.tensor.matmul(a.f32(3, 256), a["perm"][:, :], a["y1_1"][:, :], start=True, stop=True).then_inc(s.y2_pe, 1)
     nc.scalar.wait_ge(s.y2_pe, 1)
-    nc.scalar.copy(a["y2"][:, :], a.f32(2, 256)).then_inc(s.y2_act, 1)
+    nc.scalar.copy(a["y2"][:, :], a.f32(3, 256)).then_inc(s.y2_act, 1)
 def columns(a):
     return a["recv1"][:, 0:1, 0:256]
 def scatter(nc, a, s):
~~~

The bank 2 conflict should go, because the y2 copy then reads bank 3, whose next Tensor write follows il_act 2. The kernel likely passes; the open points, the choice of rows 16 to 32 and the count on sent, are the likeliest places for a further failure.

~~~text
tile_stack_siglip_confl_internlm.py: 41 modules, 1582 lines
Relative error of output 0 in the simulator: 3.650e-03
Relative error of output 1 in the simulator: 4.978e-03
Relative error of output 2 in the simulator: 6.309e-03
1 passed
~~~

The fix was run again with one part left out at a time (lines of the changed kernel):
- src/internlm/mix.py:9: needed; without it: E   concourse.bass_interp.WorkerRaceCondition: Worker process crashed during simulation: 1 (exit code 1), 2 (exit code 1), 3 (exit code 1), 4 (exit code 1), 5 (exit code 1), 6 (exit code 1), 7 (exit c
- src/internlm/mix.py:11: needed; without it: E   AssertionError: relative error 8.997365e-01 > 2e-2 in output 2
- src/internlm/mix.py:13: needed; without it: E   concourse.bass_interp.WorkerRaceCondition: Worker process crashed during simulation: 1 (exit code 1), 2 (exit code 1), 3 (exit code 1), 4 (exit code 1), 5 (exit code 1), 6 (exit code 1), 7 (exit c

## Why

The change moved the residual product in src/internlm/mix.py from PSUM bank 6 to bank 2. Scalar copies that bank into y2 and raises y2_act, on which GpSimd waits in mix.scatter. Tensor next writes bank 2 in scores.cached after il_dve 2, which Vector raises in the query rotation of src/internlm/qkv.py, with no dependence on the y2 copy. The check reported exactly this pair, the Activation read and the PE write of bank 2, as unordered. With residual's mlp.free, product and copy moved to bank 3, the kernel passed.

In these runs, the y2 copy was left unordered when the next Tensor write of its bank followed il_dve 2, whereas banks 6 and 3 held, their rewrites in scores.cached following il_act 1 and il_act 2, which Scalar raises after that copy.

Read before the verdict: src/internlm/scores.py:1-75, src/schedule.py:74-153, src/common/mlp.py:1-80, src/common/plan.py:1-80, src/prologue.py:1-80, src/internlm/plan.py:1-70, src/internlm/iqkv.py:1-80, src/internlm/qkv.py:1-80.
